# Will this change to a Trainium2 kernel pass its check?

The kernel runs 3 model parts in a row (qformer, siglip, santa) on the 8 cores of one Trainium2 chip. It is written with Tile and Bass and kept as a source tree under src/, which a build step joins into one file. The check builds it, runs it in the instruction-level simulator with the race detector on, and compares the outputs with a reference. The source before the change passes.

## The change

~~~diff
--- a/src/main.py
+++ b/src/main.py
@@ -5,7 +5,6 @@
     spec = {"qformer_mem": rows, "qformer_w_up": cols, "qformer_b_up": vec, "qformer_w_down": rows}
     for n in ("q", "k", "v"):
         spec |= {"siglip_w_" + n: cols, "siglip_b_" + n: vec}
-    spec |= {"siglip_w_up": cols, "siglip_b_up": vec, "siglip_w_down": rows}
     past = (ALL, None, None, None)
     spec |= {"santa_k_past": past, "santa_v_past": past, "santa_w_o": cols, "santa_b_o": vec, "santa_w_q": cols, "santa_b_q": vec}
     return spec
--- a/src/schedule.py
+++ b/src/schedule.py
@@ -99,23 +99,23 @@
         siglip.attention(k, s)
         st.after(s.mix_got)
         siglip_load.down_weights(k, s, st)
-        santa_load.half(k, st, "w_q", t.w_q, 0)
         siglip.out(k, s)
         st.after(s.x[1].all[1])
         for name, tensor in (("k_past", t.k_nat), ("v_past", t.v_nat)):
             santa_load.cache(k, name, tensor, st)
         santa_load.loads(k, t, st, ("w_k", "w_v"))
-        santa_load.half(k, st, "w_q", t.w_q, 1)
+        santa_load.half(k, st, "w_q", t.w_q, 0)
         siglip.ffn(k, s)
         santa.turn_keys(k, t)
         st.after(s.y.got[1])
-        santa_load.half(k, st, "w_o", t.w_o, 0)
+        santa_load.half(k, st, "w_q", t.w_q, 1)
         last(k, s, t)
         store(k, k.outs[0], k.y0_all)
         santa.new_keys(k, t)
         santa.queries_half(k, t)
         st.after(t.q_got)
-        santa_load.half(k, st, "w_o", t.w_o, 1)
+        for i in range(2):
+            santa_load.half(k, st, "w_o", t.w_o, i)
         santa.attention_half(k, t)
         store(k, k.outs[1], k.y1_all)
         santa.out_half(k, t)
--- a/src/siglip/config.py
+++ b/src/siglip/config.py
@@ -1,5 +1,6 @@
 D, NB, HEADS, DH = 1152, 9, 2, 72
 PACK, PART = 108, 36
-FF_BLOCKS = (128, 128, 128, 128, 26)
+FF_BLOCKS, FF = (128, 128, 128, 128), 512
+REST = 104
 SCALE, EPS = 0.11785113, 1e-6
 
--- a/src/siglip/layer.py
+++ b/src/siglip/layer.py
@@ -4,7 +4,7 @@
 from src.common.out_proj import project
 from src.common.warm import warm
 from src.siglip import attention as heads
-from src.siglip import residual
+from src.siglip import residual, rest
 from src.siglip.config import FF_BLOCKS
 from src.siglip.plan import ATTEND
 ALU = mybir.AluOpType
@@ -24,17 +24,18 @@
         residual.middle(k, s, p, ps, a)
         k.nc.scalar.preload_act_table_set("gelu_apprx_tanh_and_others")
     p.x[1].send(k)
+    rest.run(k, p)
 def ffn(k, p):
     with Section(k, "s_ffn") as s:
         s.pe.meet(p.w_up, p.w_down, *range(7))
-        s.act.meet(p.hid, *p.y.give, *range(5), 5)
+        s.act.meet(p.hid, *p.y.give, *range(6))
         s.dve.meet(*p.y.give, 6)
-        w = lambda j, m: p.w_up[:, j, 128 * m : 128 * m + FF_BLOCKS[m]]
-        s.act.wait(p.b_up.make(k, s, w, 9, "s_b_m", [(0, 4, 128, "s_b_up", 0), (4, 1, 26, "s_b_up4", 0)], 6))
-        marks = up(k, s, p.w_up, p.x[1], FF_BLOCKS, lambda m: p.b_up.col(m, 0, FF_BLOCKS[m]), p.hid, range(5))
+        w = lambda j, m: p.w_up[:, j, 128 * m : 128 * m + 128]
+        s.act.wait(p.b_up.make(k, s, w, 9, "s_b_m", [(0, 4, 128, "s_b_up", 0)], 6))
+        marks = up(k, s, p.w_up, p.x[1], FF_BLOCKS, p.b_up.col, p.hid, range(4))
         for bank in (1, 2):
             s.hand(bank, marks[bank])
-        down(k, s, p.w_down, p.hid, marks, p.y, 0, FF_BLOCKS, (5, 6, 0))
+        down(k, s, p.w_down, p.hid, marks, p.y, 0, FF_BLOCKS, (4, 5, 6))
     p.y.send(k, 0)
     with Section(k, "s_down") as s:
         down(k, s, p.w_down, p.hid, [], p.y, 1, FF_BLOCKS, (1, 2))
--- a/src/siglip/load.py
+++ b/src/siglip/load.py
@@ -1,14 +1,17 @@
+from concourse import bass
+from src.siglip.config import FF, REST
 def blocks(k, name):
     return k.ins["siglip_" + name].rearrange("(j p) c -> p j c", p=128)
 def loads(k, p, st):
     for t, name in zip(p.w_raw, ("w_q", "w_k", "w_v")):
         st.load(t, (t[:], blocks(k, name)))
 def up_weights(k, p, st):
-    st.load(p.w_up, (p.w_up[:], blocks(k, "w_up")))
+    st.load(p.w_up, (p.w_up[:], blocks(k, "w_up")[:, :, bass.ds(k.pid * FF, FF)]))
+    st.load(p.up_rest, (p.up_rest[:], blocks(k, "w_up")[:, :, 8 * FF :]))
 def down_weights(k, p, st):
     src = k.ins["siglip_w_down"]
-    whole = src[0:512, :].rearrange("(j p) c -> p j c", p=128)
-    st.load(p.w_down, (p.w_down[:, 0:4, :], whole), (p.w_down[0:26, 4, :], src[512:538, :]))
+    st.load(p.down_rest, (p.down_rest[:], src[8 * FF :, :].rearrange("(j p) c -> p j c", p=REST)))
+    st.load(p.w_down, (p.w_down[:], src[bass.ds(k.pid * FF, FF), :].rearrange("(j p) c -> p j c", p=128)))
 def out_rest(k, st):
     src = k.ins["siglip_w_o"].rearrange("(r h d) c -> h r d c", r=8, h=2)
     out = k.w_rest.rearrange("(h r e) c -> h r e c", h=2, r=8)
@@ -26,7 +29,7 @@
     stack.add("s_pack", i["siglip_b_q"][:], 2, 72, spread=(0, 2))
     stack.add("s_pack", i["siglip_b_k"][:], 2, 72, spread=(1, 2))
     stack.add("s_pack", i["siglip_b_v"][:], 4, 36, start=72, spread=(0, 1))
-    stack.add("s_b_up", i["siglip_b_up"][0:512], 4)
-    stack.add("s_b_up4", i["siglip_b_up"][512:538], 1, 26)
+    stack.add("s_b_up", i["siglip_b_up"][bass.ds(k.pid * FF, FF)], 4)
+    stack.add("s_b_up_rest", i["siglip_b_up"][8 * FF :], 2, REST)
     return ()
 
--- a/src/siglip/plan.py
+++ b/src/siglip/plan.py
@@ -8,10 +8,11 @@
     def __init__(self, m):
         p = m.siglip.put
         self.w_qkv = p("s_w_qkv", [128, 9, 4, 108], BF)
-        self.w_up = p("s_w_up", [128, 9, 538], BF)
-        self.w_down = p("s_w_down", [128, 5, 1152], BF)
+        self.w_up = p("s_w_up", [128, 9, 512], BF)
+        self.w_down = p("s_w_down", [128, 4, 1152], BF)
         p = m.early.again(24576).put
         self.w_raw = [p(f"s_raw_{n}", [128, 9, 144], BF) for n in ("q", "k", "v")]
+        self.up_rest, self.down_rest = p("s_up_rest", [128, 9, 208], BF), p("s_down_rest", [104, 2, 1152], BF)
         p = m.siglip_out.put
         self.w_o = [p("s_w_o0", [128, 4, 1152], BF), p("s_w_o1", [128, 5, 1152], BF)]
         p = m.kept.put
@@ -21,13 +22,13 @@
         x0 = Gathered(p, "s_x0", CUTS, 32)
         self.x = [x0, Gathered(p, "s_x1", CUTS, 32, x0.give)]
         self.mix_got = p("s_mix_got", [128, 9, 32], BF)
-        self.b_pack, self.b_up = Carried(p, "c_s_pack", 4), Carried(p, "c_s_up", 5)
+        self.b_pack, self.b_up, self.b_rest = Carried(p, "c_s_pack", 4), Carried(p, "c_s_up", 4), Carried(p, "c_s_rest", 2)
         self.qk = p("s_qk", [108, 4, 256], BF)
         self.v = p("s_v", [128, 2, 144], BF)
         self.mix_give, self.ext_give = p("s_mix_give", [128, 8, 32], BF), p("s_ext_give", [40, 8, 32], BF)
         self.r = p("s_r", [128, 9, 32], F32)
         self.xb = p("s_xb", [128, 9, 32], F32)
-        self.hid = p("s_hid", [128, 5, 256], BF)
+        self.hid, self.hid_rest = p("s_hid", [128, 4, 256], BF), p("s_hid_rest", [104, 2, 32], BF)
         self.y = Scattered(p, "s_y", (0, 6, 9))
     def shared(self):
         return [*self.x[0].all, *self.x[1].all, self.mix_got, *self.y.got]
--- a/src/siglip/residual.py
+++ b/src/siglip/residual.py
@@ -16,7 +16,7 @@
         s.dve.did(nc.vector.tensor_tensor(p.xb[:, lo:hi, :], y0T[:, 0 : hi - lo, :], wide("s_b_o", 32, lo, hi), ALU.add))
 def middle(k, s, p, ps, ready):
     nc, wide = k.nc, k.wide
-    fill = [lambda s: warm(k, 2), lambda s: warm(k, 3), lambda s: warm(k, 21)]
+    fill = [lambda s: warm(k, 2), lambda s: warm(k, 3), lambda s: warm(k, 6)]
     layer_norm(k, s, total(k, ps, p.xb, p.r), [ready], 9, 0, 32, 1e-6, lambda lo, hi: wide("s_g_m", 32, lo, hi), 1, CUTS, emit(k, s, p), fill)
     s.dve.did(nc.vector.tensor_tensor(p.xb[:], p.r[:], wide("s_b_down", 32), ALU.add))
 
--- /dev/null
+++ b/src/siglip/rest.py
@@ -0,0 +1,27 @@
+from concourse import mybir
+from src.common.lines import Section
+from src.common.matmul import chain
+from src.common.warm import warm
+from src.siglip.config import REST
+ALU = mybir.AluOpType
+ACT = mybir.ActivationFunctionType
+def run(k, p):
+    nc = k.nc
+    cols = lambda i: slice(REST * i, REST * i + REST)
+    with Section(k, "s_rest") as s:
+        s.pe.meet(p.up_rest, p.down_rest, 3, 4, 5, 6)
+        a = p.b_rest.make(k, s, lambda j, i: p.up_rest[:, j, cols(i)], 9, "s_b_m", [(0, 2, REST, "s_b_up_rest", 0)], 3)
+        s.act.wait(a)
+        for i in range(2):
+            ps = k.arena.bank(4 + i)[0:REST, 0:32]
+            a = s.pe.did(chain(nc, ps, [(p.up_rest[:, j, cols(i)], p.x[1].own(j)) for j in range(9)]))
+            s.act.wait(a)
+            a = s.act.did(nc.scalar.activation(p.hid_rest[:, i, :], ps, ACT.Gelu_apprx_tanh, bias=p.b_rest.col(i, 0, REST)))
+        s.pe.wait(a)
+        ps = k.arena.bank(6)[:, 0:288].rearrange("p (j t) -> p j t", t=32)
+        for j in range(9):
+            ins = chain(nc, ps[:, j, :], [(p.down_rest[:, i, 128 * j : 128 * j + 128], p.hid_rest[:, i, :]) for i in range(2)])
+        s.dve.wait(s.pe.did(ins))
+        s.dve.did(nc.vector.tensor_tensor(p.xb[:], ps, p.xb[:], ALU.add))
+        warm(k, 10)
+
~~~

## Review

The change adds s_up_rest and s_down_rest after the raw query, key and value tiles and moves the Santa loads. In what order does src/schedule.py load and place the stages up to line 80?

~~~text
$ cat -n src/schedule.py | sed -n '1,80p'
1	from src.common.arena import BF, F32, Arena
2	from src.common.attend import Scratch
3	from src.common.consts import Consts
4	from src.common.exchange import Exchanges
5	from src.common.lines import Section
6	from src.common.norm import Norm
7	from src.common.rows_out import natural, store
8	from src.common.setup import more_vectors, setup
9	from src.common.stream import Stream
10	from src.common.warm import Warm
11	from src.common.vectors import Columns, Stack
12	from src.qformer import layer as qformer
13	from src.qformer import load as qformer_load
14	from src.qformer.plan import Plan as QformerPlan
15	from src.santa import layer as santa
16	from src.santa import load as santa_load
17	from src.santa import residual as santa_residual
18	from src.santa.plan import Plan as SantaPlan
19	from src.siglip import layer as siglip
20	from src.siglip import load as siglip_load
21	from src.siglip import residual as siglip_residual
22	from src.siglip.pack import pack
23	from src.siglip.plan import Plan as SiglipPlan
24	class Memory:
25	    def __init__(self, a):
26	        self.kept = a.region("kept", 25 * 1024)
27	        self.early = a.region("early", 42752)
28	        self.outs = a.region("outs", 24576)
29	        self.siglip = a.region("siglip", 29120)
30	        self.siglip_out = a.region("siglip_out", 20736)
31	        self.work = a.region("work", 62 * 1024)
32	        self.last = self.work.again(36 * 1024)
33	class State:
34	    def __init__(self, tc, ins, outs):
35	        self.tc, self.nc, self.ins, self.outs = tc, tc.nc, ins, outs
36	        self.arena = Arena(self.nc)
37	        self.memory = m = Memory(self.arena)
38	        put = m.kept.put
39	        self.sems = {n: tc.alloc_semaphore("line_" + n) for n in ("pe", "act", "dve", "pool")}
40	        self.v_row_sem = tc.alloc_semaphore("v_row")
41	        self.consts, self.norm, self.attn = Consts(self, put), Norm(put), Scratch(put)
42	        self.stack, self.stack2, self.stack3, self.stack4 = (Stack(put, f"stack{i}", n) for i, n in enumerate((3, 19, 39, 100)))
43	        columns = Columns(self.stack, self.stack2, self.stack3, self.stack4)
44	        self.col, self.wide, self.cols, self.col16 = columns.col, columns.wide, columns.cols, columns.col16
45	        self.stream, self.warm = Stream(self), Warm(put, BF)
46	        self.y0_all = self.nc.dram_tensor("y0_all", [256, 768], BF)
47	        self.y1_all = self.nc.dram_tensor("y1_all", [256, 1152], BF)
48	        self.w_rest = self.nc.dram_tensor("w_rest", [128, 1152], BF)
49	def between(k, p, s):
50	    with Section(k, "q_end") as sec:
51	        a = qformer.close(k, sec, p)
52	        siglip_residual.enter(k, sec, s, p.y0T, a)
53	    s.x[0].send(k)
54	    natural(k, "y0_rows", p.y0T, p.y0, 6, (3,))
55	    k.x.gather_rows("y0", k.y0_all[:, :], p.y0[:], behind=s.x[0].all[1])
56	def last(k, s, t):
57	    with Section(k, "s_end") as sec:
58	        santa_residual.enter(k, sec, t, s.y1T, siglip.close(k, sec, s))
59	    t.h.send(k)
60	    k.x.scatter("t_res", t.res_got[:], t.res_give[:].rearrange("p (s f) -> p s f", s=8))
61	    natural(k, "y1_rows", s.y1T, s.y1, 9, (4, 5))
62	    k.x.gather_rows("y1", k.y1_all[:, :], s.y1[:], behind=t.h.all[1])
63	def run(tc, ins, outs):
64	    k = State(tc, ins, outs)
65	    m, st = k.memory, k.stream
66	    p, s, t = QformerPlan(m), SiglipPlan(m), SantaPlan(m)
67	    with tc.manual_schedule():
68	        halves = [*p.x, p.y, *s.x, s.y, t.h]
69	        names = ["k", "v", "mix0", "mix1", "y0", "s_mix", "y1", "t_res", "t_q", "t_mix", "t_y", *[n for h in halves for n in h.names()]]
70	        k.x = Exchanges(k, names, [*p.shared(), *s.shared(), *t.shared(), k.y0_all, k.y1_all])
71	        setup(k, p)
72	        qformer_load.first(k, p, st)
73	        qformer.self_half(k, p)
74	        st.after(p.mix_got[0])
75	        qformer_load.cross(k, p, st)
76	        qformer_load.later_vectors(k, k.stack3)
77	        more_vectors(k, "vectors3", k.nc.sync, k.stack3)
78	        qformer.first_out(k, p)
79	        extra = [*siglip_load.vectors(k, k.stack4), *santa_load.vectors(k, t, k.stack4)]
80	        more_vectors(k, "vectors4", k.nc.sync, k.stack4, extra)
~~~

What does the tail of src/schedule.py, where the change moves the Santa loads, hold in full?

~~~text
$ cat -n src/schedule.py | sed -n '80,123p'
80	        more_vectors(k, "vectors4", k.nc.sync, k.stack4, extra)
81	        siglip_load.out_rest(k, st)
82	        qformer.cross_queries(k, p)
83	        st.after(p.v)
84	        qformer_load.late(k, p, st)
85	        qformer.cross_half(k, p)
86	        st.after(p.mix_got[1])
87	        qformer_load.ffn_weights(k, p, st)
88	        qformer.second_out(k, p)
89	        st.after(p.x[1].all[1])
90	        siglip_load.loads(k, s, st)
91	        qformer.ffn(k, p)
92	        pack(k, s)
93	        st.after(p.y.got[1])
94	        siglip_load.out_weights(k, s, st, slice(0, 4))
95	        between(k, p, s)
96	        st.after(s.x[0].all[1])
97	        siglip_load.out_weights(k, s, st, slice(4, 8))
98	        siglip_load.up_weights(k, s, st)
99	        siglip.attention(k, s)
100	        st.after(s.mix_got)
101	        siglip_load.down_weights(k, s, st)
102	        santa_load.half(k, st, "w_q", t.w_q, 0)
103	        siglip.out(k, s)
104	        st.after(s.x[1].all[1])
105	        for name, tensor in (("k_past", t.k_nat), ("v_past", t.v_nat)):
106	            santa_load.cache(k, name, tensor, st)
107	        santa_load.loads(k, t, st, ("w_k", "w_v"))
108	        santa_load.half(k, st, "w_q", t.w_q, 1)
109	        siglip.ffn(k, s)
110	        santa.turn_keys(k, t)
111	        st.after(s.y.got[1])
112	        santa_load.half(k, st, "w_o", t.w_o, 0)
113	        last(k, s, t)
114	        store(k, k.outs[0], k.y0_all)
115	        santa.new_keys(k, t)
116	        santa.queries_half(k, t)
117	        st.after(t.q_got)
118	        santa_load.half(k, st, "w_o", t.w_o, 1)
119	        santa.attention_half(k, t)
120	        store(k, k.outs[1], k.y1_all)
121	        santa.out_half(k, t)
122	        santa.store(k, t, outs[2])
123	        k.x.close()
~~~

How does src/common/arena.py place tiles, and what does the call named again do with its byte argument of 24576 in the Siglip plan?

~~~text
$ cat -n src/common/arena.py | sed -n '1,39p'
1	from concourse import mybir
2	BF = mybir.dt.bfloat16
3	F32 = mybir.dt.float32
4	SIZE = {BF: 2, F32: 4}
5	SLAB = 206 * 1024
6	class Arena:
7	    def __init__(self, nc):
8	        self.nc = nc
9	        self.base = (nc.sbuf_base + 31) // 32 * 32
10	        self.slab = nc.alloc_sbuf_tensor("slab", [128, SLAB], mybir.dt.uint8)
11	        self.top = 0
12	        self.psum = [nc.alloc_psum_tensor(f"bank{i}", [128, 512], F32) for i in range(8)]
13	        self.tensors = {t.name: t for t in self.psum}
14	    def at(self, name, shape, dtype, offset):
15	        n = SIZE[dtype]
16	        for s in shape[1:]:
17	            n *= s
18	        end = offset + (n + 31) // 32 * 32
19	        assert end <= SLAB, f"{name} ends at {end}, past the slab"
20	        t = self.nc.alloc_sbuf_tensor_at(name, list(shape), dtype, offset=self.base + offset)
21	        self.tensors[t.name] = t
22	        return t, end
23	    def region(self, name, size):
24	        r = Region(self, name, self.top, size)
25	        self.top += size
26	        assert self.top <= SLAB, f"{name} ends at {self.top}"
27	        return r
28	    def bank(self, i, dtype=F32):
29	        ap = self.psum[i][:]
30	        return ap if dtype == F32 else ap.bitcast(dtype)
31	class Region:
32	    def __init__(self, arena, name, start, size):
33	        self.arena, self.name, self.start, self.size, self.top = arena, name, start, size, start
34	    def put(self, name, shape, dtype):
35	        t, self.top = self.arena.at(name, shape, dtype, self.top)
36	        assert self.top <= self.start + self.size, f"{name} ends at {self.top - self.start} of {self.size} in {self.name}"
37	        return t
38	    def again(self, offset=0):
39	        return Region(self.arena, self.name, self.start + offset, self.size - offset)
~~~

The again call starts a second region over the same bytes, so the new s_up_rest and s_down_rest sit in the region early from byte 24576 plus the raw tiles. Hazards to close: shared bytes in early, lost waits on the Santa loads, counts, queue order. What does the Siglip plan place?

~~~text
$ cat -n src/siglip/plan.py | sed -n '1,33p'
1	from src.common.arena import BF, F32
2	from src.common.attend import Rings
3	from src.common.carry import Carried
4	from src.common.halves import Gathered, Scattered
5	CUTS = (0, 5, 9)
6	ATTEND = Rings(rows=(0, 1, 7), shifted=(2, 3), sums=(5,), outputs=(6, 4))
7	class Plan:
8	    def __init__(self, m):
9	        p = m.siglip.put
10	        self.w_qkv = p("s_w_qkv", [128, 9, 4, 108], BF)
11	        self.w_up = p("s_w_up", [128, 9, 538], BF)
12	        self.w_down = p("s_w_down", [128, 5, 1152], BF)
13	        p = m.early.again(24576).put
14	        self.w_raw = [p(f"s_raw_{n}", [128, 9, 144], BF) for n in ("q", "k", "v")]
15	        p = m.siglip_out.put
16	        self.w_o = [p("s_w_o0", [128, 4, 1152], BF), p("s_w_o1", [128, 5, 1152], BF)]
17	        p = m.kept.put
18	        self.y1T = p("s_y1T", [128, 9, 32], BF)
19	        self.y1 = p("s_y1", [32, 1152], BF)
20	        p = m.work.again().put
21	        x0 = Gathered(p, "s_x0", CUTS, 32)
22	        self.x = [x0, Gathered(p, "s_x1", CUTS, 32, x0.give)]
23	        self.mix_got = p("s_mix_got", [128, 9, 32], BF)
24	        self.b_pack, self.b_up = Carried(p, "c_s_pack", 4), Carried(p, "c_s_up", 5)
25	        self.qk = p("s_qk", [108, 4, 256], BF)
26	        self.v = p("s_v", [128, 2, 144], BF)
27	        self.mix_give, self.ext_give = p("s_mix_give", [128, 8, 32], BF), p("s_ext_give", [40, 8, 32], BF)
28	        self.r = p("s_r", [128, 9, 32], F32)
29	        self.xb = p("s_xb", [128, 9, 32], F32)
30	        self.hid = p("s_hid", [128, 5, 256], BF)
31	        self.y = Scattered(p, "s_y", (0, 6, 9))
32	    def shared(self):
33	        return [*self.x[0].all, *self.x[1].all, self.mix_got, *self.y.got]
~~~

The region early holds 42752 bytes, as line 27 of src/schedule.py shows. Which Qformer tiles lie in early, and at which offsets?

~~~text
$ cat -n src/qformer/plan.py | sed -n '1,45p'
1	from src.common.arena import BF, F32
2	from src.common.attend import Rings
3	from src.common.carry import Carried
4	from src.common.halves import Gathered, Scattered
5	SELF = Rings(rows=(0, 1), shifted=(2, 3), sums=(5,), outputs=(4,))
6	CROSS = Rings(rows=(0, 1), shifted=(2, 3), sums=(5,), outputs=(4, 6))
7	MEMORY = (6, 5)
8	CUTS = (0, 3, 6)
9	class Plan:
10	    def __init__(self, m):
11	        p = m.early.put
12	        self.x_nat = [p("x_nat0", [96, 768], BF), p("x_nat1", [80, 768], BF), p("x_nat2", [80, 768], BF)]
13	        self.x_own = p("x_own", [32, 768], BF)
14	        self.mem_nat = p("mem_nat", [128, 1408], BF)
15	        self.w_ck, self.w_cv = ([p(f"{n}{half}", [128, 11, 384], BF) for half in (0, 1)] for n in ("w_ck", "w_cv"))
16	        p = m.outs.put
17	        self.w_o, self.w_co = (p(n, [128, 8, 768], BF) for n in ("w_o", "w_co"))
18	        p = m.kept.put
19	        self.y0T = p("y0T", [128, 6, 32], BF)
20	        self.y0 = p("y0", [32, 768], BF)
21	        p = m.work.put
22	        self.w_q, self.w_k, self.w_v, self.w_cq = (p(n, [128, 6, 128], BF) for n in ("w_q", "w_k", "w_v", "w_cq"))
23	        self.w_up = p("w_up", [128, 6, 384], BF)
24	        self.w_down = p("w_down", [128, 3, 768], BF)
25	        self.xT = p("xT", [128, 6, 256], BF)
26	        self.memT = p("memT", [128, 11, 128], BF)
27	        self.row_v, self.rows = p("q_row_v", [1, 128], BF), p("q_rows", [1, 768 * 2], BF)
28	        self.masked_bias = p("masked_bias", [128, 2], F32)
29	        self.b_cq, self.b_up = Carried(p, "c_b_cq", 1), Carried(p, "c_b_up", 3)
30	        self.qz = p("qz", [128, 3, 128], BF)
31	        self.kT = p("kT", [128, 8, 128], BF)
32	        self.v = p("v", [128, 8, 128], BF)
33	        self.kT_self = p("kT_self", [128, 256], BF)
34	        self.v_self = p("v_self", [128, 2, 128], BF)
35	        self.k_give, self.v_give = p("k_give", [128, 8, 128], BF), p("v_give", [128, 8, 128], BF)
36	        self.mix_give = p("mix_give", [128, 8, 32], BF)
37	        self.mix_got = [p(f"mix_got{n}", [128, 8, 32], BF) for n in (0, 1)]
38	        self.xb = p("xb", [128, 6, 32], F32)
39	        self.r = p("r", [128, 6, 32], F32)
40	        x0 = Gathered(p, "x0", CUTS, 32)
41	        self.x = [x0, Gathered(p, "x1", CUTS, 32, x0.give)]
42	        self.hid = p("hid", [128, 3, 256], BF)
43	        self.y = Scattered(p, "y", (0, 4, 6))
44	    def shared(self):
45	        return [self.kT, self.v, *self.mix_got, *self.x[0].all, *self.x[1].all, *self.y.got]
~~~

The region early starts after kept, and its owners decide whether the new tiles are shared. Which Santa tiles lie in early, and at which offsets?

~~~text
$ cat -n src/santa/plan.py | sed -n '1,26p'
1	from src.common.arena import BF, F32
2	from src.common.carry import Carried
3	from src.common.halves import Gathered
4	CUTS = (0, 8, 16)
5	class Plan:
6	    def __init__(self, m):
7	        p = m.early.again().put
8	        self.w_k, self.w_v = p("t_w_k", [128, 16, 128], BF), p("t_w_v", [128, 16, 128], BF)
9	        self.w_q, self.w_o = ([p(f"t_{n}{i}", [128, 8, 256], BF) for i in range(2)] for n in ("w_q", "w_o"))
10	        p = m.kept.put
11	        self.rows = p("t_rows", [1, 128 + 256], BF)
12	        p = m.outs.again().put
13	        self.k_nat, self.v_nat = p("t_k_nat", [80, 12, 4, 128], BF), p("t_v_nat", [81, 12, 4, 128], BF)
14	        p = m.last.put
15	        self.kT = p("t_kT", [128, 12 * 321 + 48], BF)
16	        self.res_give, self.res_got = p("t_res_give", [128, 16 * 12], BF), p("t_res_got", [128, 8, 24], BF)
17	        self.h = Gathered(p, "t_h", CUTS, 12)
18	        self.q_give, self.q_got = p("t_q_give", [128, 8, 24], BF), p("t_q_got", [128, 16, 24], BF)
19	        self.b_k, self.b_q = Carried(p, "c_t_k", 1), Carried(p, "c_t_q", 2)
20	        self.v_new = p("t_v_new", [12, 128], BF)
21	        self.pT = p("t_pT", [81, 4, 192], BF)
22	        self.diag = p("t_diag", [128, 3, 64], BF)
23	        self.mix_give, self.mix_all = p("t_mix_give", [128, 192], BF), p("t_mix_all", [128, 8, 192], BF)
24	        self.y, self.y_all = p("t_y", [96, 256], BF), p("t_y_all", [96, 8, 256], BF)
25	    def shared(self):
26	        return [self.res_got, *self.h.all, self.q_got, self.mix_all, self.y_all]
~~~

Santa tiles end at 24576 in early, where s_raw_q starts; Qformer w_cv0 and w_cv1 span 25856 to 42752 and thus share bytes with s_up_rest and s_down_rest. The schedule takes k.stream as st and calls st.after before many of the loads, and the change moves the Santa halves across these marks. How does src/common/stream.py order a load against earlier readers?

~~~text
$ cat -n src/common/stream.py | sed -n '1,25p'
1	SLOTS = 8
2	RUN = 768
3	def chunks(n, run=RUN):
4	    parts = -(-n // run)
5	    cuts = [n * i // parts for i in range(parts + 1)]
6	    return [slice(a, b) for a, b in zip(cuts, cuts[1:])]
7	class Stream:
8	    def __init__(self, k):
9	        self.k, self.turn, self.gate = k, 0, None
10	        self.ring = [k.tc.alloc_semaphore(f"ring{i}") for i in range(SLOTS)]
11	    def take(self):
12	        self.turn += 1
13	        return self.ring[(self.turn - 1) % SLOTS]
14	    def load(self, tensor, *parts, reads=(), run=RUN, queue=None):
15	        sem, queue = self.take(), queue or self.k.nc.sync
16	        gate, self.gate = self.gate, None
17	        tensors = [t[:] for t in (tensor, gate, *reads) if t is not None]
18	        pieces = [(v[..., c], x[..., c]) for v, x in parts for c in chunks(v.shape[-1], run)]
19	        with self.k.tc.tile_critical(name=f"load{self.turn}", done={(sem, 16 * len(pieces)): tensors}):
20	            if gate is not None:
21	                queue.keepalive_nop([queue.lower_ap(gate[:])])
22	            for view, source in pieces:
23	                queue.dma_start(out=view, in_=source).then_inc(sem, 16)
24	    def after(self, buffer):
25	        self.gate = buffer
~~~

The new src/siglip/rest.py uses Section, meet, wait and did from src/common/lines.py. How do these count semaphores, and what does meet do with tiles and bank numbers?

~~~text
$ cat -n src/common/lines.py | sed -n '1,47p'
1	import re
2	class Line:
3	    def __init__(self, engine, sem, psum):
4	        self.engine, self.sem, self.psum, self.n = engine, sem, psum, 0
5	    def did(self, ins):
6	        ins.then_inc(self.sem, 1)
7	        self.n += 1
8	        return self, self.n
9	    def wait(self, *marks):
10	        for line, n in marks:
11	            self.engine.wait_ge(line.sem, n)
12	    def meet(self, *tensors):
13	        tensors = [self.psum[t] if isinstance(t, int) else t for t in tensors]
14	        self.engine.clobber_nop([self.engine.lower_ap(t[:]) for t in tensors])
15	    def settle(self):
16	        if self.n:
17	            self.engine.wait_ge(self.sem, self.n)
18	class Section:
19	    def __init__(self, k, name):
20	        self.k, self.name, self.done, self.handed = k, name, {}, set()
21	        nc, psum = k.nc, k.arena.psum
22	        engines = {"pe": nc.tensor, "act": nc.scalar, "dve": nc.vector, "pool": nc.gpsimd}
23	        self.pe, self.act, self.dve, self.pool = (Line(e, k.sems[n], psum) for n, e in engines.items())
24	        self.lines = self.pe, self.act, self.dve, self.pool
25	    def hand(self, tensor, *marks):
26	        tensor = self.k.arena.psum[tensor] if isinstance(tensor, int) else tensor
27	        for line, n in marks:
28	            self.done.setdefault((line.sem, n), []).append(tensor[:])
29	        self.handed.add(tensor.name)
30	    def counted(self, sem, total, *tensors):
31	        self.done[(sem, total)] = [t[:] for t in tensors]
32	        self.handed.update(t.name for t in tensors)
33	    def __enter__(self):
34	        self.guard = self.k.tc.tile_critical(name=self.name, done=self.done)
35	        self.guard.__enter__()
36	        return self
37	    def __exit__(self, kind, value, trace):
38	        if kind is None:
39	            tensors = self.k.arena.tensors
40	            for line in self.lines:
41	                if not line.n:
42	                    continue
43	                body = " ".join(str(i) for i in self.k.nc.cur_bb.bb.instructions if str(i.engine) == str(line.engine.engine))
44	                named = dict.fromkeys(re.findall(r"sym_ap\(([^)]*)\)", body))
45	                rest = [tensors[n][:] for n in named if n in tensors and n not in self.handed]
46	                self.done.setdefault((line.sem, line.n), []).extend(rest)
47	        return self.guard.__exit__(kind, value, trace)
~~~

Qformer, Siglip and Santa plans all place Carried tiles, and the change adds c_s_rest with 2 columns. Which engines and banks does Carried.make use, and what mark does it return?

~~~text
$ cat -n src/common/carry.py | sed -n '1,20p'
1	from concourse import mybir
2	from src.common.arena import F32
3	from src.common.matmul import chain
4	ALU = mybir.AluOpType
5	class Carried:
6	    def __init__(self, put, name, n):
7	        self.cols = put(name, [128, n], F32)
8	    def make(self, k, s, w, nb, norm_bias, parts, bank):
9	        ps = k.arena.bank(bank)
10	        for first, n, rows, _, _ in parts:
11	            for i in range(first, first + n):
12	                ins = chain(k.nc, ps[0:rows, i : i + 1], [(w(j, i), k.col16(norm_bias, j)) for j in range(nb)])
13	        a = s.pe.did(ins)
14	        s.dve.wait(a)
15	        for first, n, rows, name, at in parts:
16	            base = k.cols(name, at, n)[0:rows, :]
17	            a = s.dve.did(k.nc.vector.tensor_tensor(self.cols[0:rows, first : first + n], ps[0:rows, first : first + n], base, ALU.add))
18	        return a
19	    def col(self, i, lo=0, hi=128):
20	        return self.cols[lo:hi, i : i + 1]
~~~

Sections and loads enter tile_critical with a done table, and the new s_rest section has no act or dve meets. Sections and loads rely on rules of tile_critical that src/ does not show. Which pages in docs/ describe the critical section, its done table and the clobber or keepalive nops?

~~~text
$ grep -rnE 'tile_critical|clobber_nop|keepalive_nop' docs
(library or docs, not printed)
~~~

The grep in docs pointed to docs/trainium-docs/programming-models/02-tile.md, lines 86 to 180, for critical sections. How do sections wait on entry and what must done list?

~~~text
$ cat -n docs/trainium-docs/programming-models/02-tile.md | sed -n '112,184p'
(library or docs, not printed)
~~~

For a section with done=, 02-tile.md says that Tile holds an instruction of the body until prior work on the tensors it accesses is done, that tensors put on shared bytes by alloc_sbuf_tensor_at under different names count as aliases, whose accesses are ordered in code beyond a body and where a body begins or ends, and that the listed values are counted from the entry. The change moves loads of w_q and w_o later in the sync queue. Which Santa sections read w_q or w_o, and could they hold up what the gates await?

~~~text
$ cat -n src/santa/layer.py | sed -n '1,49p'
1	from src.common.lines import Section
2	from src.common.warm import warm
3	from src.santa import attention, keys, projections
4	def turn_keys(k, p):
5	    with Section(k, "t_keys") as s:
6	        for view, value in ((p.q_got[:, 8:16, :], 0.0), (p.kT[:, 12 * 321 :], 0.0)):
7	            s.pool.settle()
8	            s.pool.did(k.nc.gpsimd.memset(view, value))
9	        keys.turn(k, s, p, (3, 4, 5, 6))
10	def new_keys(k, p):
11	    with Section(k, "t_key") as s:
12	        projections.new_key(k, s, p)
13	def queries_half(k, p):
14	    with Section(k, "t_queries") as s:
15	        s.pe.meet(*p.w_q, 4, 5)
16	        s.dve.meet(p.q_give, 4, p.b_q.cols)
17	        s.act.meet(p.q_give, 5, p.b_q.cols)
18	        projections.queries(k, s, p)
19	    k.x.scatter("t_q", p.q_got[:, 0:8, :], p.q_give[:])
20	    with Section(k, "t_value") as s:
21	        projections.new_value(k, s, p, k.v_row_sem)
22	        s.counted(k.v_row_sem, 16 * 12, p.v_nat, p.v_new)
23	def attention_half(k, p):
24	    with Section(k, "t_attention") as s:
25	        s.dve.meet(k.attn.maxes, k.attn.recip, p.diag, p.mix_give, 0, 1, 2, 6)
26	        s.act.meet(p.pT, k.attn.recip, 3, 4, 5)
27	        s.pe.meet(p.kT, *range(7))
28	        attention.run(k, s, p)
29	        warm(k, 14)
30	    k.x.gather("t_mix", p.mix_all[:], p.mix_give[:])
31	def out_half(k, p):
32	    nc, ones, ident = k.nc, k.consts.ones, k.consts.ident
33	    with Section(k, "t_out") as s:
34	        s.dve.meet(p.y, 0)
35	        s.pe.meet(*p.w_o, 0)
36	        ps = k.arena.bank(0)[0:96, 0:256]
37	        nc.tensor.matmul(ps, lhsT=ones[0:1, 0:96], rhs=p.rows[:, 128:384], start=True, stop=False)
38	        res = p.res_got[:].rearrange("p c (b i) -> p (c b) i", i=2)
39	        for i in range(2):
40	            nc.tensor.matmul(ps[:, 128 * i : 128 * i + 128], lhsT=res[:, :, i], rhs=ident[:], start=False, stop=False)
41	        warm(k, 6)
42	        mix = p.mix_all[:].rearrange("p c (b h) -> p (c b) h", h=16)
43	        for h in range(16):
44	            ins = nc.tensor.matmul(ps, lhsT=mix[:, :, h], rhs=p.w_o[h // 8][:, h % 8, :], start=False, stop=h == 15)
45	        s.dve.wait(s.pe.did(ins))
46	        s.dve.did(nc.vector.tensor_copy(p.y[:], ps))
47	    k.x.gather("t_y", p.y_all[:], p.y[:])
48	def store(k, p, out):
49	    k.nc.sync.dma_start(out=out.rearrange("b (s c) -> b s c", s=8), in_=p.y_all[:])
~~~

In src/santa/layer.py, t_queries meets w_q at line 15, and t_out meets w_o at line 35 and reads it at line 44, each behind its gate's exchange. Does the check agree that the changed kernel passes?

## Verdict

1. The change gives each core 512 columns and computes the 208 left over in s_rest, for its own tokens.
2. Early memory: raw tiles end at 24576+3*2592=32352, s_up_rest at 36096, s_down_rest at 40704, below 42752. Santa ends at 24576. Both cover w_cv bytes; for sections with done=, 02-tile.md says that Tile takes tensors which alloc_sbuf_tensor_at put on shared bytes under different names as aliases and orders their accesses in code beyond a body and where a body begins or ends, as before.
3. s_rest: nc.vector waits for bank 3's bias, nc.scalar for that and banks 4 and 5, nc.tensor for both activations, nc.vector for bank 6. Tile's waits for earlier work on what each instruction of this done= body uses cover give, xb and unmet tiles.
4. Queue: the s_rest weights precede the s_x1 gate; w_q precedes the q_got gate, which the t_q exchange behind t_queries opens, and w_o is read in t_out.
5. Heaviest risk: unmet accesses of s_rest and bank 5; Tile's waits for earlier work close them. Open: splitting a two-dimensional k.pid slice; likely legal.

Forecast: passes.

## The check

~~~text
tile_stack_qformer_siglip_santa.py: 45 modules, 1534 lines
Relative error of output 0 in the simulator: 3.476e-03
Relative error of output 1 in the simulator: 4.519e-03
Relative error of output 2 in the simulator: 5.263e-03
1 passed
~~~

## What the pass rests on

The check passed, so Tile's waits for earlier work and the waits in s_rest suffice together. A candidate to remove is the vector engine's wait on s_rest's bank 6 product in src/siglip/rest.py. Which lines in lib/concourse tell how the race detector treats PSUM?

~~~text
$ grep -rnE 'RaceCondition|potentially conflicting with|class .*Race|race_detect.*psum|psum.*race' lib/concourse
(library or docs, not printed)
~~~

For bank 6, which lines in src/common/attend.py write an output bank before s_rest reads columns 0 to 288 there?

~~~text
$ grep -rnE 'outputs|matmul\(|chain\(|o\[' src/common/attend.py
7:    def __init__(self, rows, shifted, sums, outputs):
8:        self.rows, self.shifted, self.sums, self.outputs = rows, shifted, sums, outputs
10:        return [*self.rows, *self.shifted, *self.sums, *self.outputs]
27:            a = pe.did(nc.tensor.matmul(ps, lhsT=q, rhs=keys[:, 128 * each * c : 128 * each * (c + 1)], start=True, stop=True))
45:            nc.tensor.matmul(ps, lhsT=ones[:], rhs=shift, start=True, stop=False)
48:                ins = nc.tensor.matmul(ps[:, 128 * t : 128 * t + 128], lhsT=keys[:, at : at + 128], rhs=q, start=False, stop=t == each - 1)
55:        if u >= len(rings.outputs):
56:            pe.wait(freed[u - len(rings.outputs)])
61:            ins = chain(nc, total, pairs, start=c == 0, stop=c == pieces - 1)
70:        o = k.arena.bank(rings.outputs[u % len(rings.outputs)])
72:            ins = chain(nc, o[rows, cols], [(value(t), pT[:, u, t, :]) for t in range(tiles)])
92:        s.dve.meet(self.diag, self.maxes, self.recip, *rings.rows, *rings.outputs, *more)
~~~

Bank 6 was also the bank of Qformer's memory work by MEMORY in src/qformer/plan.py. Which lines in src/qformer/memory.py and src/qformer/layer.py write that bank?

~~~text
$ grep -rnE 'MEMORY|ps = |make\(|down\(|up\(' src/qformer
src/qformer/self_attention.py:11:    kps, qps = a.bank(3)[:, 0:256], a.bank(4)[:, 0:256]
src/qformer/self_attention.py:12:    vps = a.bank(5)[:, 0:256].rearrange("p (t c) -> p t c", c=128)
src/qformer/self_attention.py:30:    groups = heads.whole(lambda t: p.v_self[:, t, :])
src/qformer/layer.py:7:from src.qformer.plan import CROSS, MEMORY, SELF
src/qformer/layer.py:22:        s.pe.meet(4, *MEMORY)
src/qformer/layer.py:67:        a = p.b_up.make(k, s, w, 6, "q_b_c", [(0, 3, 128, "q_b_up", 0)], 6)
src/qformer/layer.py:70:        marks = up(k, s, p.w_up, p.x[1], BLOCKS, p.b_up.col, p.hid, (0, 1, 2))
src/qformer/layer.py:72:        down(k, s, p.w_down, p.hid, marks, p.y, 0, BLOCKS, (3, 4))
src/qformer/layer.py:75:        down(k, s, p.w_down, p.hid, [], p.y, 1, BLOCKS, (6,))
src/qformer/plan.py:7:MEMORY = (6, 5)
src/qformer/memory.py:4:from src.qformer.plan import MEMORY
src/qformer/memory.py:8:    for bank, (lo, hi) in ((MEMORY[0], (0, 8)), (BANK, (8, 11))):
src/qformer/memory.py:14:    nc, ps = k.nc, k.arena.bank(MEMORY[b])
src/qformer/memory.py:23:    ps = k.arena.bank(MEMORY[b])
src/qformer/memory.py:25:    s.hand(MEMORY[b], a)
src/qformer/memory.py:28:    ps = k.arena.bank(MEMORY[b])[:, 0:384]
src/qformer/cross_attention.py:7:    a = p.b_cq.make(k, s, lambda j, i: p.w_cq[:, j, :], 6, "q_b_a", [(0, 1, 128, "q_b_cq", 0)], 2)
src/qformer/cross_attention.py:11:    ps = k.arena.bank(3)[:, 0:256]
~~~

The library grep pointed to race_detector.pyi, lines 41 to 53, which name RaceCondition and kinds of it. attend.py line 72 writes output banks, and Qformer's second down uses bank 6. Does dropping nc.vector's wait in src/siglip/rest.py let its addition reach bank 6 unordered with the matmuls?

In s_rest, s.dve.wait(s.pe.did(ins)) is the order between the tensor engine's 18 matmuls into bank 6 (9 columns blocks times 2 row blocks) and the vector engine's addition of that bank to s_xb. Tile adds no waits between instructions of one body, and the later s_ffn waits do not act inside it. Without it, the vector engine runs on after the bias addition and reads bank 6, whose bytes an earlier stage wrote, while no edge leads from that read to the matmuls or back. Likely the race detector raises.

~~~diff
--- a/src/siglip/rest.py
+++ b/src/siglip/rest.py
@@ -21,7 +21,7 @@
         ps = k.arena.bank(6)[:, 0:288].rearrange("p (j t) -> p j t", t=32)
         for j in range(9):
             ins = chain(nc, ps[:, j, :], [(p.down_rest[:, i, 128 * j : 128 * j + 128], p.hid_rest[:, i, :]) for i in range(2)])
-        s.dve.wait(s.pe.did(ins))
+        s.pe.did(ins)
         s.dve.did(nc.vector.tensor_tensor(p.xb[:], ps, p.xb[:], ALU.add))
         warm(k, 10)
 
~~~

Data race: a RaceCondition on bank 6 between the vector engine's tensor_tensor in src/siglip/rest.py and the tensor engine's matmuls into that bank, on likely every core that gets so far before the run ends.

~~~text
tile_stack_qformer_siglip_santa.py: 45 modules, 1534 lines
E   concourse.bass_interp.WorkerRaceCondition: Worker process crashed during simulation: 1 (exit code 1), 2 (exit code 1), 3 (exit code 1), 4 (exit code 1), 5 (exit code 1), 6 (exit code 1), 7 (exit code 1), 8 (exit code 1)
E   Worker 1 raised bass_rust.PsumBankConflict: PSUM bank conflict (core 0): PE WRITE(bank6) and the earlier DVE READ(bank6) both use PSUM bank 6, partitions 0-31, and nothing orders them: the earlier instruction is DVE instruction #117 and engine PE is only synchronized with DVE instructions through #116. Two engines may not access one 2048-byte PSUM bank within the same 32-partition quadrant at the same time, reads included and whether or not their bytes overlap (here partitions 0-127 on DVE and 0-127 on PE): the bank is one single-ported RAM per partition and the hardware does not arbitrate. On trn2 the NEFF runs to completion and NRT reports TRAINIUM_NC_ERROR_TYPE_PSUM_COLLISION (NRT_EXEC_COMPLETED_WITH_ERR, code 1004), a colliding read can return corrupted data and a colliding Activation or DVE write is mostly dropped; measured for every pairing of a PE write, an Activation read or write and a DVE read or write in one block, clean across quadrants and across banks. Order the two with a semaphore wait, or put them on different banks. (neuron-cc's scheduler fences such pairs, in a
E   Prior Instruction I-1946 : DVE TensorTensor wait:S[DMAHOSTGEN0_88]>=80 out=[dt.float32@timed_kernel/s_xb_196_set:[[288, 128], [1, 288]]] in=[dt.float32@bank6_set:[[512, 128], [1, 288]], dt.float32@timed_kernel/s_xb_196_set:[[288, 128], [1, 288]]] op=AluOpType.add  update:S[line_dve]++1 layer=timed_kernel
E   Current Instruction I-1928 :  PE Matmult wait:S[ring0]>=128 out=[dt.float32@bank6_set:[[512, 128], [1, 32]]] in=[dt.bfloat16@timed_kernel/s_hid_rest_198_set:[[64, 104], [1, 32]], dt.bfloat16@timed_kernel/s_down_rest_176_set:[[2304, 104], [1, 128]]] start_tensor_calc=True stop_tensor_calc=False tile_size=(128, 128) tile_position=(0, 0)  layer=timed_kernel
E   Prior READ AP: PhysicalAccessPattern(ap=[[512, 128], [1, 288]], offset=0, dtype=dt.float32, dynamic_ap_info=None, memref='bank6', memsetref='bank6_set', shape_register=None, bass_ap=None)
E   Current WRITE AP: PhysicalAccessPattern(ap=[[512, 128], [1, 32]], offset=0, dtype=dt.float32, dynamic_ap_info=None, memref='bank6', memsetref='bank6_set', shape_register=None, bass_ap=None)
E   Prior Instruction Traceback:
E     File "test_sim_stack_qformer_siglip_santa.py", line 1161, in test_tile_stack_qformer_siglip_santa
E       _rtest()
E     File "test_sim_stack_qformer_siglip_santa.py", line 867, in test_tile_stack_qformer_siglip_santa
E       _ret = tile_stack_qformer_siglip_santa_kernel(tc, ins, outs)
E     File "src/main.py:12, in tile_stack_qformer_siglip_santa_kernel
E       schedule__run(tc, ins, outs)
E     File "src/schedule.py:102, in schedule__run
E       siglip_layer__out(k, s)
E     File "src/siglip/layer.py:27, in siglip_layer__out
E       siglip_rest__run(k, p)
E     File "src/siglip/rest.py:25, in siglip_rest__run
E       s.dve.did(nc.vector.tensor_tensor(p.xb[:], ps, p.xb[:], siglip_rest__ALU.add))
E   Current Instruction Traceback:
E     File "test_sim_stack_qformer_siglip_santa.py", line 1161, in test_tile_stack_qformer_siglip_santa
E       _rtest()
E     File "test_sim_stack_qformer_siglip_santa.py", line 867, in test_tile_stack_qformer_siglip_santa
E       _ret = tile_stack_qformer_siglip_santa_kernel(tc, ins, outs)
E     File "src/main.py:12, in tile_stack_qformer_siglip_santa_kernel
E       schedule__run(tc, ins, outs)
E     File "src/schedule.py:102, in schedule__run
E       siglip_layer__out(k, s)
E     File "src/siglip/layer.py:27, in siglip_layer__out
E       siglip_rest__run(k, p)
E     File "src/siglip/rest.py:23, in siglip_rest__run
E       ins = common_matmul__chain(nc, ps[:, j, :], [(p.down_rest[:, i, 128 * j : 128 * j + 128], p.hid_rest[:, i, :]) for i in range(2)])
E     File "src/common/matmul.py:4, in common_matmul__chain
E       ins = nc.tensor.matmul(out, lhsT=lhsT, rhs=rhs, start=start and i == 0, stop=stop and i == last)
E   (The other workers' errors are in this exception's `raised`, and on stderr.)
1 failed
~~~

## Why

In src/siglip/rest.py, s.dve.wait(s.pe.did(ins)) makes the vector engine wait on line_pe for the matmuls into PSUM bank 6 before it adds that bank to s_xb. By 02-tile.md, Tile puts no waits between the instructions of a tile_critical body. With this wait the check printed "1 passed". With it removed, worker 1 raised PsumBankConflict: nothing ordered a matmul's write to bank 6 and the earlier vector read, DVE instruction #117, since PE was synchronized with DVE only through #116. The runs isolate this wait alone; the placement of s_up_rest and s_down_rest, the other waits of s_rest and the moved w_q and w_o loads were not tested separately.

Vector reads of matmul results in PSUM held with a wait on the tensor engine's count, in s_rest as in Carried.make, and the read in s_rest failed once its wait was removed.

Read before the verdict: src/schedule.py:1-80, src/schedule.py:80-123, src/common/arena.py:1-39, src/siglip/plan.py:1-33, src/qformer/plan.py:1-45, src/santa/plan.py:1-26, src/common/stream.py:1-25, src/common/lines.py:1-47, src/common/carry.py:1-20, docs/trainium-docs/programming-models/02-tile.md:112-184, src/santa/layer.py:1-49.
